# Will this change to a Trainium2 kernel pass its check?

The kernel runs 3 model parts in a row (tinystar, lstm, stablelm) on the 8 cores of one Trainium2 chip. It is written with Tile and Bass and kept as a source tree under src/, which a build step joins into one file. The check builds it, runs it in the instruction-level simulator with the race detector on, and compares the outputs with a reference. The source before the change passes.

## The change

~~~diff
--- a/src/common/norm.py
+++ b/src/common/norm.py
@@ -1,18 +1,17 @@
 from src.common.types import P, Act, Alu
-def stats(s, c, chunks, p, eps):
-    nc = s.lanes.nc
+def stats(s, chunks, p, eps):
     for i, x in enumerate(chunks):
-        s.dve.mark(nc.vector.bn_stats(p.st[:, i, :], x))
-    finish_stats(s, c, p, eps)
-def finish_stats(s, c, p, eps):
+        s.dve.mark(s.lanes.nc.vector.bn_stats(p.st[:, i, :], x))
+    finish_stats(s, p, eps)
+def finish_stats(s, p, eps):
     nc = s.lanes.nc
     s.dve.wait_self()
     s.dve.mark(nc.vector.bn_aggr(p.mv[:], p.st[:]))
     s.dve.wait_self()
-    n = s.dve.mark(nc.vector.tensor_scalar(p.rstd[:], p.mv[:, 1:2], eps, None, Alu.add))
-    s.pool.wait(s.dve, n)
-    n = s.pool.mark(nc.gpsimd.tensor_tensor(p.rstd[:], p.rstd[:], c.minus_half[:], Alu.pow))
-    s.dve.wait(s.pool, n)
+    s.dve.mark(nc.vector.tensor_scalar(p.rstd[:], p.mv[:, 1:2], eps, None, Alu.add))
+    s.done(s.dve, p.st, p.mv, p.rstd)
+def power(lanes, c, p):
+    lanes.nc.gpsimd.tensor_tensor(p.rstd[:], p.rstd[:], c.minus_half[:], Alu.pow)
 def centre(s, out, x, p):
     return s.dve.mark(s.lanes.nc.vector.tensor_scalar(out, x, p.mv[:, 0:1], p.rstd[:, 0:1], Alu.subtract, Alu.mult))
 def turn(s, c, bank, ps, tiles, ready):
--- a/src/common/stream.py
+++ b/src/common/stream.py
@@ -1,7 +1,10 @@
 RING = 10
 class Load:
     def __init__(self, tensor, *copies):
-        self.tensor, self.copies = tensor, copies
+        self.tensor, self.copies, self.names = tensor, copies, [tensor.name]
+    def over(self, *tensors):
+        self.names += [t.name for t in tensors]
+        return self
 class Slots:
     def __init__(self, tensors):
         self.tensors, self.put, self.got = tensors, 0, 0
@@ -31,7 +34,7 @@
         for load in self.loads[self.sent:self.sent + n]:
             lane = self.rings[self.sent % RING]
             s.sp.wait(lane, lane.n)
-            s.claim(s.sp, load.tensor.name)
+            s.claim(s.sp, *load.names)
             for out, in_ in load.copies:
                 s.load(lane, out, in_)
             s.done(lane, load.tensor)
--- a/src/duet.py
+++ b/src/duet.py
@@ -1,3 +1,4 @@
+from src.common import norm
 from src.common.order import Section
 from src.lstm import cell, project, start, steps
 from src.stablelm import attend, heads, load, output
@@ -26,10 +27,11 @@
         return lambda s: project.pair(s, self.arena, self.c, self.ls, i, 7)
     def first_rows(self, s):
         project.first_rows(s, self.arena, self.c, self.ls, 6)
-    def normed(self, s):
-        ready = heads.statistics(s, self.c, self.sl)
-        heads.turned(s, self.arena, self.c, self.sl, ready)
+    def statistics(self, s):
+        heads.statistics(s, self.sl)
         load.own_input(s, self.c, self.sl, self.own[4])
+    def turned(self, s):
+        heads.turned(s, self.arena, self.c, self.sl)
     def qkv(self, part):
         return lambda s: heads.project(s, self.arena, self.c, self.sl, part)
     def spread(self, s):
@@ -40,8 +42,8 @@
             (self.second_drive, self.own_inputs(0), self.turn(2), self.by_step(2), self.by_step(3), self.pump(1)),
             (self.own_inputs(1), self.drive(1, range(4)), self.turn(2), self.pump(1)),
             (self.project(0), self.first_rows, self.turn(2), self.by_step(4), self.pump(1)),
-            (self.by_step(5), self.own_inputs(2), self.drive(2, range(4)), self.turn(2), self.pump(1)),
-            (self.normed, self.by_step(6), self.turn(2), self.pump(1)),
+            (self.by_step(5), self.own_inputs(2), self.drive(2, range(4)), self.statistics, self.turn(2), self.pump(1)),
+            (self.turned, self.by_step(6), self.turn(2), self.pump(1)),
             (self.by_step(7), self.own_inputs(3), self.drive(3, range(4)), self.qkv(0), self.pump(1)),
             (self.qkv(1), self.project(1), self.turn(1), self.pump(1)),
             (self.spread, self.project(2), self.turn(2), self.pump(1)),
@@ -56,14 +58,19 @@
             steps.run(lanes, arena, c, ls, n, self.exchange, pieces)
             if n == 2:
                 self.exchange.gather(sl.x[:], ls.first[:])
+            if n == 3:
+                norm.power(lanes, c, sl)
+            if n == 5:
+                lanes.nc.gpsimd.memset(sl.qx[:], 0.0)
         with Section(lanes, "last_rows") as s:
             self.keys.turn(s, 32 - self.keys.next)
             self.stream.pump(s, len(self.stream.loads) - self.stream.sent)
             self.project(3)(s)
+        for px in sl.px:
+            lanes.nc.gpsimd.memset(px[:], 0.0)
         send_outputs()
         with Section(lanes, "decode") as s:
             d = attend.Decode(s, arena, c, sl)
-            d.prepare()
             for g in range(4):
                 d.scores(g)
             for g in range(4):
--- a/src/lstm/load.py
+++ b/src/lstm/load.py
@@ -15,5 +15,5 @@
     w_own = own(c.pid, ins["lstm_w_o"].rearrange("(k p) (c u) -> p c k u", p=P, c=8)).rearrange("p c k u -> p (c k) u")
     h0 = [Load(t, (t[:], ins["lstm_h0"][:, i * HID // 2:(i + 1) * HID // 2])) for i, t in enumerate(p.h0)]
     return [gate_columns(c.pid, p.w_back, ins["lstm_w_back"]), gate_columns(c.pid, p.w_in, ins["lstm_w_in"]), *h0, Load(p.c0, (p.c0[:], c0)),
-            b_in, Load(p.b_row, (p.b_row[:], b_row)), Load(p.w_own, (p.w_own[:], w_own))]
+            Load(p.b_row, (p.b_row[:], b_row)), b_in, Load(p.w_own, (p.w_own[:], w_own))]
 
--- a/src/schedule.py
+++ b/src/schedule.py
@@ -21,8 +21,10 @@
     keys = stablelm_load.cache(sl.keys, ins["stablelm_k_past"])
     values = stablelm_load.cache(sl.values, ins["stablelm_v_past"])
     w_q, w_k, w_v, w_o = stablelm_load.weights(ins, sl)
-    return [*first, *second[:3], *keys[:2], *second[3:], *lstm_load.loads(ins, c, ls), w_q, w_k, w_v, *keys[2:], *values[:4],
-            w_o, *values[4:]]
+    slots = ts.slots.tensors
+    w_back, w_in, h0a, h0b, c0, *rest = lstm_load.loads(ins, c, ls)
+    start = [w_v.over(slots[6]), w_in.over(slots[0]), w_back.over(slots[1]), h0a.over(slots[0]), h0b.over(slots[1]), c0.over(slots[6]), *rest]
+    return [*first, *second[:3], *keys[:2], *second[3:9], w_q, w_k, *second[9:], *start, *keys[2:], *values[:4], w_o, *values[4:]]
 def run(tc, ins, outs):
     nc = tc.nc
     arena, lanes = Arena(nc), Lanes(tc)
--- a/src/stablelm/attend.py
+++ b/src/stablelm/attend.py
@@ -5,13 +5,6 @@
     def __init__(self, s, arena, c, p):
         self.s, self.nc, self.arena, self.c, self.p = s, s.lanes.nc, arena, c, p
         self.scored, self.turned, self.weighed, self.spreads, self.mixed, self.taken = ({} for _ in range(6))
-    def prepare(self):
-        s, p = self.s, self.p
-        for px in p.px:
-            s.pool.wait_self()
-            s.pool.mark(self.nc.gpsimd.memset(px[:], 0.0))
-        self.cleared = s.pool.n
-        s.done(s.pool, *p.px)
     def scores(self, g):
         s, nc, p = self.s, self.nc, self.p
         ps = self.arena.bank(g)
@@ -56,7 +49,6 @@
         s.dve.mark(nc.vector.tensor_scalar(p.weights[:, g, :], p.weights[:, g, :], col(4), None, Alu.mult))
         s.dve.mark(nc.vector.tensor_tensor(col(5), col(2), col(4), Alu.mult))
         s.dve.wait_self()
-        s.dve.wait(s.pool, self.cleared)
         src = p.weights[:, g, :].rearrange("p (r s k) -> p r s k", r=2, s=2)
         out = p.px[g][:].rearrange("p b r (h s) -> p h r s b", s=2)
         for h in range(HEADS):
--- a/src/stablelm/heads.py
+++ b/src/stablelm/heads.py
@@ -1,14 +1,15 @@
 from src.common import norm
 from src.common.types import P, Act, Alu, Axis
 from src.stablelm.config import BATCH, E, EPS, GROUPS, HALF, HEADS, KT, OWN, PER, ROT
-def statistics(s, c, p):
+def halves(p):
     x = p.x[:].rearrange("b r n -> b (r n)")
-    norm.stats(s, c, [x[:, h * 512:(h + 1) * 512] for h in range(2)], p, EPS)
-    s.done(s.pool, p.rstd, c.minus_half)
-    ready = [norm.centre(s, p.xn[:, h * 512:(h + 1) * 512], x[:, h * 512:(h + 1) * 512], p) for h in range(2)]
-    s.done(s.dve, p.st, p.mv, p.rstd, p.xn, p.x)
-    return ready
-def turned(s, arena, c, p, ready):
+    return [x[:, h * 512:(h + 1) * 512] for h in range(2)]
+def statistics(s, p):
+    norm.stats(s, halves(p), p, EPS)
+    s.done(s.dve, p.x)
+def turned(s, arena, c, p):
+    ready = [norm.centre(s, p.xn[:, h * 512:(h + 1) * 512], x, p) for h, x in enumerate(halves(p))]
+    s.done(s.dve, p.mv, p.rstd, p.xn, p.x)
     for h, lane in enumerate((s.dve, s.act)):
         ps = arena.bank16(6 + h)
         n = norm.turn(s, c, 6 + h, ps, [p.xn[:, k * P:(k + 1) * P] for k in range(4 * h, 4 * h + 4)], ready[h])
@@ -72,8 +73,6 @@
     return k
 def spread(s, arena, c, p, ready):
     nc = s.lanes.nc
-    n = s.pool.mark(nc.gpsimd.memset(p.qx[:], 0.0))
-    s.done(s.pool, p.qx)
     s.pe.wait(s.act, ready)
     for u, (lane, do) in enumerate(((s.dve, nc.vector.tensor_copy), (s.act, nc.scalar.copy))):
         ps = arena.bank16(6 + u)
@@ -82,7 +81,6 @@
             last = nc.tensor.transpose(ps[:, i * P:(i + 1) * P], p.qd[:, 2 * u + i, :], c.ident[:])
         k = s.pe.mark(last)
         lane.wait(s.pe, k)
-        lane.wait(s.pool, n)
         src = ps[:, 0:2 * P].rearrange("p (h b) -> p h b", b=BATCH)
         out = p.qx[:].rearrange("p b (h s) -> p s h b", s=2)
         for t in range(2):
--- a/src/tinystar/attend.py
+++ b/src/tinystar/attend.py
@@ -1,45 +1,50 @@
 from src.common.order import Section
 from src.common.types import P, Act, Alu, Axis
 from src.tinystar.config import E, GROUPS, JT, PER, ROWS, upper
+PASS = (0, 2, 1, 3)
 class Attend:
     def __init__(self, s, arena, c, p, l):
         self.s, self.nc, self.arena, self.c, self.p, self.l = s, s.lanes.nc, arena, c, p, l
-        self.scored, self.topped, self.based, self.turned, self.weighed, self.mixed, self.ended = ({} for _ in range(7))
+        self.scored, self.topped, self.based, self.turned, self.weighed, self.mixed = ({} for _ in range(6))
+        self.rowed, self.inverted, self.ended = ({} for _ in range(3))
+        self.order = [(g, m) for g in range(GROUPS) for m in PASS]
         self.chunks = []
     def keys(self):
         s, nc, p, kvall = self.s, self.nc, self.p, self.p.kvall[self.l]
         by_tile = lambda rows: kvall[rows].rearrange("p r (j i) -> p j r i", i=16)
         out = lambda t, rows, j: t[rows, j:j + 4, :].rearrange("p j (r i) -> p j r i", i=16)
         low, high = slice(0, E), slice(E, P)
-        for j in (0, 4):
-            self.keyed = s.act.mark(nc.scalar.copy(out(p.kt, low, j), by_tile(low)[:, j:j + 4]))
-            n = s.pool.mark(nc.gpsimd.tensor_copy(out(p.vrow, high, j), by_tile(high)[:, j:j + 4]))
-        s.done(s.pool, p.vrow, kvall)
-        s.done(s.act, p.kt, kvall)
-        s.pe.wait(s.pool, n)
+        for t, rows in ((p.kt, low), (p.vrow, high)):
+            for j in (0, 4):
+                n = s.act.mark(nc.scalar.copy(out(t, rows, j), by_tile(rows)[:, j:j + 4]))
+            if t is p.kt:
+                self.keyed = n
+        s.done(s.act, p.kt, p.vrow, kvall)
+        s.pe.wait(s.act, n)
         ps = self.arena.bank16(7)
         for j in range(JT):
             last = nc.tensor.transpose(ps[:, j * E:(j + 1) * E], p.vrow[high, j, :], self.c.ident[high, high])
         n = s.pe.mark(last)
         s.act.wait(s.pe, n)
         self.valued = s.act.mark(nc.scalar.copy(p.vt[:, :, 0:E], ps[:, 0:JT * E].rearrange("p (j e) -> p j e", e=E)))
-    def score(self, g, m):
-        s, nc, p, n = self.s, self.nc, self.p, 4 * g + m
+    def score(self, n):
+        s, nc, p, (g, m) = self.s, self.nc, self.p, self.order[n]
         if n >= 2:
             s.pe.wait(s.dve, self.topped[n - 2])
         lhs = p.qt[0:E, g, m * P:(m + 1) * P]
         keys = p.kvall[self.l][0:E].rearrange("p r (j i) -> p j r i", i=16)
         nj = 2 * m + 2
         for b in range(0, nj, 4):
-            tiles = min(4, nj - b)
-            out, last = self.arena.bank(2 * (n % 2) + b // 4), b + 4 >= nj
+            tiles, last = min(4, nj - b), b + 4 >= nj
+            out = self.arena.bank(b // 4 if m > 1 else 2)
             nc.tensor.matmul(out[:, 0:tiles * P], lhsT=lhs, rhs=keys[:, b:b + tiles], start=True, stop=not last)
         self.scored[n] = s.pe.mark(nc.tensor.matmul(out[:, (tiles - 2) * P:tiles * P], lhsT=self.c.ident[:], rhs=p.mask[:], start=False, stop=True))
-    def top(self, g, m):
-        s, n = self.s, 4 * g + m
+    def top(self, n):
+        s, (g, m) = self.s, self.order[n]
         s.dve.wait(s.pe, self.scored[n])
-        ps = self.arena.bank(2 * (n % 2), 2)[:, 0:(2 * m + 2) * P]
-        self.topped[n] = s.dve.mark(self.nc.vector.reduce_max(self.p.top[:, n:n + 1], ps, axis=Axis.X, negate=True))
+        ps = self.arena.bank(0, 2) if m > 1 else self.arena.bank(2)
+        col = self.p.top[:, 4 * g + m:4 * g + m + 1]
+        self.topped[n] = s.dve.mark(self.nc.vector.reduce_max(col, ps[:, 0:(2 * m + 2) * P], axis=Axis.X, negate=True))
     def chunk(self):
         n = len(self.chunks)
         if n >= 2:
@@ -82,39 +87,66 @@
             if g >= 2:
                 s.pe.wait(s.dve, self.ended[g - 2])
         first = j // 2 * P
-        out = self.arena.bank(6 + g % 2)[:, first:]
+        out = self.arena.bank(6 + g % 2)[0:E + 1, first:]
         self.mixed[g, j] = s.pe.mark(self.nc.tensor.matmul(out, lhsT=p.vt[:, j, :], rhs=p.pt[n % 4][:, 0:512 - first], start=j == 0,
                                                            stop=j == JT - 1, skip_group_check=True))
-    def end(self, g):
+    def invert(self, g):
         s, nc, p = self.s, self.nc, self.p
-        ps, inv = self.arena.bank(6 + g % 2), p.inv[g % 2]
-        s.dve.wait(s.pe, self.mixed[g, JT - 1])
-        s.dve.mark(nc.vector.reciprocal(inv[:], ps[E:P, :]))
+        s.act.wait(s.pe, self.mixed[g, JT - 1])
+        n = s.act.mark(nc.scalar.copy(p.sums[E:E + 1, :], self.arena.bank(6 + g % 2)[E:E + 1, :]))
+        s.pe.wait(s.act, n)
+        if g:
+            s.pe.wait(s.dve, self.inverted[g - 1])
+        ps = self.arena.bank(3)[:, 0:4]
+        for m in range(4):
+            last = nc.tensor.matmul(ps[:, m:m + 1], lhsT=p.sums[E:E + 1, m * P:(m + 1) * P], rhs=p.one[E:E + 1, :], start=m == 0, stop=m == 3,
+                                    skip_group_check=True)
+        n = s.pe.mark(last)
+        s.dve.wait(s.pe, n)
+        self.inverted[g] = s.dve.mark(nc.vector.reciprocal(p.inv[:], ps))
+        if g:
+            s.dve.wait(s.pe, self.rowed[g - 1])
         s.dve.wait_self()
+        for m in range(4):
+            n = s.dve.mark(nc.vector.tensor_scalar(p.diag[:, m, :], self.c.ident[:], p.inv[:, m:m + 1], None, Alu.mult))
+        self.diagonal = n
+    def divide(self, g):
+        s, nc, p = self.s, self.nc, self.p
+        ps = self.arena.bank(6 + g % 2)
+        s.pe.wait(s.dve, self.diagonal)
+        for m in range(4):
+            last = nc.tensor.matmul(ps[E:P, m * P:(m + 1) * P], lhsT=p.ones[:], rhs=p.diag[:, m, :], start=m == 0, stop=m == 3, skip_group_check=True)
+        self.rowed[g] = s.pe.mark(last)
+        s.act.wait(s.pe, self.rowed[g])
+        if g:
+            s.act.wait(s.dve, self.ended[g - 1])
+        s.dve.wait(s.act, s.act.mark(nc.scalar.copy(p.wide[:], ps[E:P, :])))
         view = lambda t: t.rearrange("p (m h i) -> p h m i", h=PER, i=ROWS)
         heads = [upper(4 * g + h) for h in range(PER)]
         for u in sorted({u for u, _ in heads}):
             h0, n = [u for u, _ in heads].index(u), sum(v == u for v, _ in heads)
             k = heads[h0][1]
-            out = p.mix[u * E:(u + 1) * E, k:k + n, :].rearrange("p k (m i) -> p k m i", i=ROWS)
             for i in range(n):
-                self.ended[g] = s.dve.mark(nc.vector.tensor_tensor(out[:, i], view(ps[0:E, :])[:, h0 + i], view(inv[:])[:, h0 + i], Alu.mult))
+                out = p.mix[u * E:(u + 1) * E, k + i, :].rearrange("p (m i) -> p m i", i=ROWS)
+                s.dve.mark(nc.vector.tensor_tensor(out, view(ps[0:E, :])[:, h0 + i], view(p.wide[:])[:, h0 + i], Alu.mult))
+        self.ended[g] = s.dve.n
     def finish(self):
         s, p, (b01, b23, b45, b67) = self.s, self.p, self.arena.pairs
         s.done(s.pe, p.qt, p.kt, p.kvall[self.l], p.vrow, p.vt, p.top, p.mask, p.maskt, self.c.ident, *p.pt, b01, b23, b45, b67)
-        s.done(s.act, p.vt, *p.pt, b45, b67)
-        s.done(s.dve, p.qt, p.mix, p.top, *p.inv, b01, b23, b45, b67)
+        s.done(s.pe, p.sums, p.one, p.ones, p.diag)
+        s.done(s.act, p.vt, p.sums, p.wide, *p.pt, b45, b67)
+        s.done(s.dve, p.qt, p.mix, p.top, p.inv, p.diag, p.wide, b01, b23, b45, b67)
 def run(lanes, arena, c, p, l, stream, loads):
     with Section(lanes, f"attend{l}") as s:
         a = Attend(s, arena, c, p, l)
-        a.score(0, 0)
+        a.score(0)
         s.sp.wait(s.pe, a.scored[0])
         stream.pump(s, loads)
-        a.top(0, 0)
-        for m in range(1, 4):
-            a.score(0, m)
-            a.top(0, m)
-            if m == 1:
+        a.top(0)
+        for n in range(1, 4):
+            a.score(n)
+            a.top(n)
+            if n == 1:
                 a.keys()
         a.base(0)
         for g in range(GROUPS):
@@ -123,12 +155,17 @@
                 a.weigh(g, j)
                 if j:
                     a.mix(g, j - 1)
+                if j == 1 and g:
+                    a.invert(g - 1)
+                if j == 3 and g:
+                    a.divide(g - 1)
                 if j % 2 and g + 1 < GROUPS:
-                    a.score(g + 1, j // 2)
-                    a.top(g + 1, j // 2)
+                    a.score(4 * (g + 1) + j // 2)
+                    a.top(4 * (g + 1) + j // 2)
             if g + 1 < GROUPS:
                 a.base(g + 1)
             a.mix(g, JT - 1)
-            a.end(g)
+        a.invert(GROUPS - 1)
+        a.divide(GROUPS - 1)
         a.finish()
 
--- a/src/tinystar/ffn.py
+++ b/src/tinystar/ffn.py
@@ -42,26 +42,27 @@
     return groups
 def run(lanes, arena, c, p, l, stream, loads):
     pairs = arena.pairs
-    with Section(lanes, f"ffn{l}") as s:
+    with Section(lanes, f"out{l}") as s:
         w_o = p.slots.take()
         residual(s, arena, c, p, l, p.mix, [w_o], 0, lambda k: None)
         p.slots.free(s, w_o)
-        s.done(s.pe, p.mix)
         stream.pump(s, loads[0])
-        norm.finish_stats(s, c, p, EPS)
+        norm.finish_stats(s, p, EPS)
+        s.done(s.pe, p.mix, p.rows[l], c.ones, pairs[1])
+        s.done(s.dve, pairs[1], *p.x)
+    norm.power(lanes, c, p)
+    with Section(lanes, f"ffn{l}") as s:
         tiles = normed(s, arena, c, p, l, G_M, B_M)
         s.done(s.dve, p.mv, p.xn)
-        s.done(s.pool, p.rstd, c.minus_half)
         ups = [p.slots.take() for _ in range(4)]
         groups = up(s, arena, p, l, ups, tiles)
         s.done(s.pe, p.ht, p.xn, pairs[0], pairs[2], pairs[3])
         s.done(s.act, p.ht, p.hid, p.vec[l], pairs[0], pairs[2], pairs[3])
         stream.pump(s, loads[1])
-        s.sp.wait(s.pe, s.pe.n)
-        stream.pump(s, loads[2])
         downs = [p.slots.take() for _ in range(4)]
         residual(s, arena, c, p, l, p.hid, downs, D, lambda k: s.pe.wait(s.act, groups[k // 4]))
         p.slots.free(s, *downs)
         s.done(s.pe, p.hid, p.rows[l], pairs[1], c.ident, c.ones)
-        s.done(s.dve, p.st, p.rstd, p.ht, p.vec[l], pairs[1], pairs[3], *p.x)
+        norm.finish_stats(s, p, EPS)
+        s.done(s.dve, p.ht, p.vec[l], pairs[1], pairs[3], *p.x)
 
--- a/src/tinystar/layers.py
+++ b/src/tinystar/layers.py
@@ -1,12 +1,14 @@
 from src.tinystar import attend, ffn, project, start
 from src.tinystar.config import LAYERS
 def run(lanes, arena, c, p, stream, exchange, ins):
-    start.run(lanes, arena, c, p, stream, ins)
+    gap, vectors = start.run(lanes, arena, c, p, stream, ins)
     for l in range(LAYERS):
         project.run(lanes, arena, c, p, l)
         exchange.gather(p.kvall[l][:], p.kv[:])
         if l == 0:
+            start.later(lanes, arena, c, p, ins, gap, vectors)
+        attend.run(lanes, arena, c, p, l, stream, (7, 8)[l])
+        if l == 0:
             start.second_vectors(lanes, arena, c, p)
-        attend.run(lanes, arena, c, p, l, stream, (7, 6)[l])
-        ffn.run(lanes, arena, c, p, l, stream, ((1, 4, 2), (1, 1, 13))[l])
+        ffn.run(lanes, arena, c, p, l, stream, ((1, 6), (1, 10))[l])
 
--- a/src/tinystar/plan.py
+++ b/src/tinystar/plan.py
@@ -16,13 +16,18 @@
         self.kt = act.take("ts_kt", [E + 1, JT, P], BF16)
         self.kv = act.take("ts_kv", [P, P], BF16)
         self.vrow = act.take("ts_vrow", [P, JT, P], BF16)
-        self.vt = act.take("ts_vt", [P, JT, P], BF16)
+        self.vt = act.take("ts_vt", [P, JT, E + 1], BF16)
         self.st = act.take("ts_st", [P, 2, 6], F32)
         self.mv = act.take("ts_mv", [P, 2], F32)
         self.rstd = act.take("ts_rstd", [P, 1], F32)
         self.top = act.take("ts_top", [P, 12], BF16)
         self.pt = [act.take(f"ts_pt{i}", [P, 512], BF16) for i in range(4)]
-        self.inv = [act.take(f"ts_inv{i}", [E, 512], F32) for i in range(2)]
+        self.sums = act.take("ts_sums", [E + 1, 512], F32)
+        self.one = act.take("ts_one", [E + 1, 1], F32)
+        self.ones = act.take("ts_ones", [P, E], BF16)
+        self.inv = act.take("ts_inv", [P, 4], F32)
+        self.diag = act.take("ts_diag", [P, 4, P], BF16)
+        self.wide = act.take("ts_wide", [E, 512], F32)
         self.mix = act.take("ts_mix", [P, KT, P], BF16)
         self.hid = act.take("ts_hid", [P, FFN // P, P], BF16)
         const = arena.region("const", skip=2048)
--- a/src/tinystar/project.py
+++ b/src/tinystar/project.py
@@ -1,7 +1,7 @@
 from src.common import norm
 from src.common.order import Section
 from src.common.types import P, Act, Alu
-from src.tinystar.config import B_A, B_KV, B_Q, D, E, EPS, G_A, HALF, HEADS, KT, PER, ROWS, SCALE
+from src.tinystar.config import B_A, B_KV, B_Q, D, E, G_A, HALF, HEADS, KT, PER, ROWS, SCALE
 def normed(s, arena, c, p, l, gain, bias):
     vec = p.vec[l]
     ready = norm.centre(s, p.xn[:, 0:HALF], p.x[0][:], p)
@@ -48,14 +48,10 @@
     s.done(s.dve, p.qt, p.vec[l])
     s.done(s.act, p.qt, p.vec[l])
 def run(lanes, arena, c, p, l):
+    norm.power(lanes, c, p)
     with Section(lanes, f"project{l}") as s:
-        if l == 0:
-            norm.stats(s, c, [x[:] for x in p.x], p, EPS)
-        else:
-            norm.finish_stats(s, c, p, EPS)
         tiles = normed(s, arena, c, p, l, G_A, B_A)
-        s.done(s.dve, p.st, p.mv, p.xn, *p.x)
-        s.done(s.pool, p.rstd, c.minus_half)
+        s.done(s.dve, p.mv, p.xn, *p.x)
         keys_values(s, arena, p, l, tiles)
         s.done(s.pe, p.xn, c.ident)
         queries(s, arena, p, l, p.slots.take(), tiles)
--- a/src/tinystar/start.py
+++ b/src/tinystar/start.py
@@ -1,14 +1,18 @@
+from src.common import norm
 from src.common.order import Section
 from src.common.types import F32, P, Alu
 from src.tinystar import load
-from src.tinystar.config import E, HALF, LAYERS, NEG, ROWS
+from src.tinystar.config import E, EPS, HALF, LAYERS, NEG, ROWS
+def constants(nc, p, gap):
+    for g in range(P // ROWS):
+        nc.gpsimd.iota(gap[ROWS * g:ROWS * (g + 1), :], [[-128, 2], [-1, 8], [-8, 16]], base=0, channel_multiplier=8,
+                       allow_small_or_imprecise_dtypes=True)
+    nc.gpsimd.memset(p.vt[:, :, E:E + 1], 1.0)
+    nc.gpsimd.memset(p.one[E:E + 1, :], 1.0)
+    nc.gpsimd.memset(p.ones[:], 1.0)
+    nc.gpsimd.memset(p.kt[E:E + 1, :, :], 1.0)
 def masks(s, arena, c, p, gap):
     nc = s.lanes.nc
-    for g in range(P // ROWS):
-        s.pool.wait_self()
-        n = s.pool.mark(nc.gpsimd.iota(gap[ROWS * g:ROWS * (g + 1), :], [[-128, 2], [-1, 8], [-8, 16]], base=0, channel_multiplier=8,
-                                       allow_small_or_imprecise_dtypes=True))
-    s.dve.wait(s.pool, n)
     s.dve.mark(nc.vector.tensor_scalar(gap[:], gap[:], c.core[:, 0:1], 0.0, Alu.add, Alu.is_ge))
     s.dve.wait_self()
     n = s.dve.mark(nc.vector.tensor_scalar(p.mask[:], gap[:], 1.0, -NEG, Alu.subtract, Alu.mult))
@@ -19,7 +23,6 @@
     n = s.pe.mark(last)
     s.act.wait(s.pe, n)
     s.act.mark(nc.scalar.copy(p.maskt[:].rearrange("p j n -> p (j n)"), ps))
-    s.done(s.pool, gap)
     s.done(s.dve, gap, p.mask, c.core)
     s.done(s.act, p.maskt, arena.pairs[3])
     s.done(s.pe, arena.pairs[3])
@@ -34,16 +37,19 @@
         s.dve.wait(tokens, tokens.n)
         for h in range(2):
             s.dve.mark(nc.vector.tensor_copy(p.x[h][:], p.xn[:, h * HALF:(h + 1) * HALF]))
+        s.dve.wait_self()
+        norm.stats(s, [x[:] for x in p.x], p, EPS)
         s.done(s.dve, p.xn, *p.x)
+        load.vector_columns(s, arena, c, p, 0, 4, vectors[0])
+        s.done(s.pe, arena.pairs[2], c.ident)
+        s.done(s.dve, arena.pairs[2])
+    return gap, vectors
+def later(lanes, arena, c, p, ins, gap, vectors):
+    constants(lanes.nc, p, gap)
+    with Section(lanes, "masks") as s:
         masks(s, arena, c, p, gap)
-        load.vector_columns(s, arena, c, p, 0, 4, vectors[0])
-        for ones in (p.vt[:, :, E:P], p.kt[E:E + 1, :, :]):
-            s.pool.wait_self()
-            s.pool.mark(nc.gpsimd.memset(ones, 1.0))
-        s.done(s.pool, p.vt, p.kt)
         load.vectors(s, ins, p, 1, vectors[1])
-        s.done(s.pe, arena.pairs[2], p.mask, c.ident)
-        s.done(s.dve, arena.pairs[2])
+        s.done(s.pe, p.mask, c.ident)
 def second_vectors(lanes, arena, c, p):
     with Section(lanes, "vectors") as s:
         load.vector_columns(s, arena, c, p, 1, 5, Arrived())
~~~

## Review

The diff moves tile writes such as memset of sl.px, sl.qx and the stream's load order, and resizes tiles taken from arena regions. Where are the regions, and the takes in them, placed over the whole source tree?

~~~text
$ grep -rnE 'region\(|\.take\(|class |skip=' src
src/duet.py:4:class Duet:
src/tinystar/start.py:28:    gap = arena.region("act", skip=36 * 1024).take("gap", [P, 2 * P], F32)
src/tinystar/start.py:52:class Arrived:
src/tinystar/project.py:61:        queries(s, arena, p, l, p.slots.take(), tiles)
src/tinystar/plan.py:4:class Plan:
src/tinystar/plan.py:6:        act = arena.region("act")
src/tinystar/plan.py:7:        self.x = [act.take(f"ts_x{h}", [P, D // 2], F32) for h in range(2)]
src/tinystar/plan.py:8:        self.kvall = [act.take("ts_kvall0", [P, 8, P], BF16)]
src/tinystar/plan.py:9:        self.wkv = [act.take("ts_wkv0", [P, KT, P], BF16)]
src/tinystar/plan.py:10:        act = arena.region("act", skip=12 * 1024)
src/tinystar/plan.py:11:        self.kvall.append(act.take("ts_kvall1", [P, 8, P], BF16))
src/tinystar/plan.py:12:        self.wkv.append(act.take("ts_wkv1", [P, KT, P], BF16))
src/tinystar/plan.py:13:        self.xn = act.take("ts_xn", [P, D], BF16)
src/tinystar/plan.py:14:        self.ht = act.take("ts_ht", [P, KT, P], BF16)
src/tinystar/plan.py:15:        self.qt = act.take("ts_qt", [E + 1, GROUPS, 512], BF16)
src/tinystar/plan.py:16:        self.kt = act.take("ts_kt", [E + 1, JT, P], BF16)
src/tinystar/plan.py:17:        self.kv = act.take("ts_kv", [P, P], BF16)
src/tinystar/plan.py:18:        self.vrow = act.take("ts_vrow", [P, JT, P], BF16)
src/tinystar/plan.py:19:        self.vt = act.take("ts_vt", [P, JT, P], BF16)
src/tinystar/plan.py:20:        self.st = act.take("ts_st", [P, 2, 6], F32)
src/tinystar/plan.py:21:        self.mv = act.take("ts_mv", [P, 2], F32)
src/tinystar/plan.py:22:        self.rstd = act.take("ts_rstd", [P, 1], F32)
src/tinystar/plan.py:23:        self.top = act.take("ts_top", [P, 12], BF16)
src/tinystar/plan.py:24:        self.pt = [act.take(f"ts_pt{i}", [P, 512], BF16) for i in range(4)]
src/tinystar/plan.py:25:        self.inv = [act.take(f"ts_inv{i}", [E, 512], F32) for i in range(2)]
src/tinystar/plan.py:26:        self.mix = act.take("ts_mix", [P, KT, P], BF16)
src/tinystar/plan.py:27:        self.hid = act.take("ts_hid", [P, FFN // P, P], BF16)
src/tinystar/plan.py:28:        const = arena.region("const", skip=2048)
src/tinystar/plan.py:29:        self.mask = const.take("ts_mask", [P, 2 * P], BF16)
src/tinystar/plan.py:30:        self.maskt = const.take("ts_maskt", [P, 2, P], BF16)
src/tinystar/plan.py:31:        self.rows = [const.take(f"ts_rows{l}", [1, 2 * D], BF16) for l in range(LAYERS)]
src/tinystar/plan.py:32:        self.vrows = [const.take(f"ts_vrows{l}", [VECTORS - B_Q, P], BF16) for l in range(LAYERS)]
src/tinystar/plan.py:33:        self.vec16 = [const.take(f"ts_vec16{l}", [P, B_Q], BF16) for l in range(LAYERS)]
src/tinystar/plan.py:34:        self.vec = [const.take(f"ts_vec{l}", [P, VECTORS], F32) for l in range(LAYERS)]
src/tinystar/plan.py:35:        ring = arena.region("ring")
src/tinystar/plan.py:36:        self.slots = Slots([ring.take(f"ts_w{i}", [P, 6, D], BF16) for i in range(7)])
src/tinystar/ffn.py:46:        w_o = p.slots.take()
src/tinystar/ffn.py:55:        ups = [p.slots.take() for _ in range(4)]
src/tinystar/ffn.py:62:        downs = [p.slots.take() for _ in range(4)]
src/tinystar/attend.py:4:class Attend:
(135 lines in all)
~~~

The result placed gap at src/tinystar/start.py line 28 and the other TinyStar tiles in src/tinystar/plan.py lines 6 to 36, with wkv0 before a second region that skips 12 KB, and the ring as seven slots of P by 6 by D; the other models' regions were cut off. The diff puts claims over ring slots in src/schedule.py and memsets of sl.px and sl.qx in src/duet.py; which regions hold those and what defines region, claim and Section?

~~~text
$ grep -rnE 'region\(.*|def claim|def done|class Section|class Arena|\"(sl|st|qx|px|ls)_?[a-z0-9]*\"|def gather|self\.(qx|px|w_in|w_back|h0|c0|w_own|b_row|w_q|w_k|w_v|weights) =' src
src/tinystar/start.py:28:    gap = arena.region("act", skip=36 * 1024).take("gap", [P, 2 * P], F32)
src/tinystar/start.py:30:    with Section(lanes, "start") as s:
src/tinystar/plan.py:6:        act = arena.region("act")
src/tinystar/plan.py:10:        act = arena.region("act", skip=12 * 1024)
src/tinystar/plan.py:28:        const = arena.region("const", skip=2048)
src/tinystar/plan.py:35:        ring = arena.region("ring")
src/schedule.py:37:    vectors = lanes.dma("sl_vectors")
src/schedule.py:40:        with Section(lanes, "sl_small") as s:
src/schedule.py:42:        with Section(lanes, "sl_columns") as s:
src/common/arena.py:23:class Arena:
src/common/arena.py:31:    def region(self, name, skip=0):
src/common/order.py:28:class Section:
src/common/order.py:40:    def done(self, lane, *tensors, at=None):
src/common/order.py:44:    def claim(self, lane, *what):
src/common/consts.py:7:        region = arena.region("const")
src/common/consts.py:12:        scratch = arena.region("ring")
src/common/exchange.py:13:    def gather(self, every, mine, pattern="R p f -> S p R f"):
src/lstm/plan.py:5:        early = arena.region("act", skip=3072)
src/lstm/plan.py:7:        act = arena.region("act", skip=12 * 1024)
src/lstm/plan.py:9:        self.h0t = act.take("ls_h0t", [P, KT, SEQS], BF16)
src/lstm/plan.py:11:        self.xown = act.take("ls_xown", [P, STEPS, SEQS], BF16)
src/lstm/plan.py:14:        self.gate = act.take("ls_gate", [P, 4, SEQS], F32)
src/lstm/plan.py:15:        self.prod = act.take("ls_prod", [P, 2, SEQS], F32)
src/lstm/plan.py:16:        self.xsend = act.take("ls_xsend", [P, STEPS, FT, PER], BF16)
src/lstm/plan.py:17:        self.yt = act.take("ls_yt", [P, 2, SEQS], BF16)
src/lstm/plan.py:18:        self.y1 = act.take("ls_y1", [SEQS, STEPS, P], BF16)
src/lstm/plan.py:19:        self.y0 = arena.region("act", skip=46080).take("y0", [P, FT * P], BF16)
src/lstm/plan.py:20:        const = arena.region("const", skip=11 * 1024)
src/lstm/plan.py:21:        self.w_own = const.take("ls_w_own", [P, KT, P], BF16)
src/lstm/plan.py:24:        self.w_in = arena.region("ring").take("ls_w_in", [P, KT, 4 * P], BF16)
src/lstm/plan.py:25:        self.w_back = arena.region("ring", skip=9 * 1024).take("ls_w_back", [P, KT, 4 * P], BF16)
src/lstm/plan.py:26:        self.h0 = [arena.region("ring", skip=(8 + 9 * i) * 1024).take(f"ls_h0{i}", [SEQS, HID // 2], BF16) for i in range(2)]
src/lstm/plan.py:27:        late = arena.region("ring", skip=62 * 1024)
src/lstm/plan.py:28:        self.c0 = late.take("ls_c0", [SEQS, P], BF16)
src/lstm/plan.py:29:        self.b_row = late.take("ls_b_row", [1, P], BF16)
src/lstm/plan.py:30:        self.first = late.take("ls_first", [P, P], BF16)
src/stablelm/plan.py:7:        const = arena.region("const", skip=14 * KB + 512)
src/stablelm/plan.py:8:        self.rows = const.take("sl_rows", [2 * KT, P], BF16)
src/stablelm/plan.py:9:        self.vec = const.take("sl_vec", [P, 2 * KT], F32)
src/stablelm/plan.py:10:        self.bias = const.take("sl_bias", [1, 3 * OWN], BF16)
(76 lines in all)
~~~

Arena is at src/common/arena.py line 23; Section, done and claim start at lines 28, 40 and 44 of src/common/order.py; LSTM's c0 sits at 62 KB of the ring. How do done and claim order accesses, and how does a section end relative to engine code outside it?

~~~text
$ cat -n src/common/order.py | sed -n '1,80p'
1	class Lane:
2	    def __init__(self, engine, sem):
3	        self.engine, self.sem, self.n, self.seen = engine, sem, 0, {}
4	    def mark(self, inst, by=1):
5	        inst.then_inc(self.sem, by)
6	        self.n += by
7	        return self.n
8	    def wait(self, other, n):
9	        if n > self.seen.get(other, 0):
10	            self.engine.wait_ge(other.sem, n)
11	            self.seen[other] = n
12	    def wait_self(self):
13	        self.wait(self, self.n)
14	class Lanes:
15	    def __init__(self, tc):
16	        nc = tc.nc
17	        self.tc, self.nc = tc, nc
18	        self.pe = Lane(nc.tensor, tc.alloc_semaphore("lane_pe"))
19	        self.act = Lane(nc.scalar, tc.alloc_semaphore("lane_act"))
20	        self.dve = Lane(nc.vector, tc.alloc_semaphore("lane_dve"))
21	        self.pool = Lane(nc.gpsimd, tc.alloc_semaphore("lane_pool"))
22	        self.sp = Lane(nc.sync, None)
23	        self.dmas = []
24	    def dma(self, name):
25	        lane = Lane(None, self.tc.alloc_semaphore(name))
26	        self.dmas.append(lane)
27	        return lane
28	class Section:
29	    def __init__(self, lanes, name):
30	        self.lanes, self.name, self.keys, self.credits, self.arrivals = lanes, name, {}, {}, {}
31	        self.pe, self.act, self.dve, self.pool, self.sp = lanes.pe, lanes.act, lanes.dve, lanes.pool, lanes.sp
32	    def _all(self):
33	        return [self.pe, self.act, self.dve, self.pool, self.sp, *self.lanes.dmas]
34	    def __enter__(self):
35	        for lane in self._all():
36	            lane.n, lane.seen = 0, {}
37	        self.guard = self.lanes.tc.tile_critical(name=self.name, done=self.keys)
38	        self.guard.__enter__()
39	        return self
40	    def done(self, lane, *tensors, at=None):
41	        self.keys.setdefault((lane.sem, lane.n if at is None else at), []).extend(t[:] for t in tensors)
42	    def give(self, what, lane, n=None):
43	        self.credits.setdefault(what, []).append((lane, lane.n if n is None else n))
44	    def claim(self, lane, *what):
45	        for one in what:
46	            for other, n in self.credits.pop(one, ()):
47	                lane.wait(other, n)
48	    def arrived(self, lane, tensor):
49	        if tensor.name in self.arrivals:
50	            lane.wait(*self.arrivals[tensor.name])
51	    def load(self, lane, out, in_, *tensors, engine=None):
52	        n = lane.mark((engine or self.lanes.nc.sync).dma_start(out=out, in_=in_), 16)
53	        if tensors:
54	            self.done(lane, *tensors)
55	        return n
56	    def __exit__(self, *args):
57	        if args[0] is None:
58	            for lane in self._all():
59	                if lane.n:
60	                    self.keys.setdefault((lane.sem, lane.n), [])
61	        return self.guard.__exit__(*args)
~~~

The previous grep showed that sl tiles begin at line 8 of src/stablelm/plan.py. At which byte offsets do the StableLM weights, st, mv, rstd, qx and px lie, and with whom do they share a region?

~~~text
$ cat -n src/stablelm/plan.py | sed -n '1,50p'
1	from src.common.types import BF16, F32, P
2	from src.stablelm.config import BATCH, CHUNK, GROUPS, HALF, HEADS, KT, OWN, PER, ROT, RUN
3	KB = 1024
4	VALUES = (("ring", 18 * KB), ("ring", 27 * KB), ("ring", 36 * KB), ("ring", 45 * KB), ("raw", 0), ("raw", 8 * KB), ("ring", 54 * KB), ("ring", 0))
5	class Plan:
6	    def __init__(self, arena):
7	        const = arena.region("const", skip=14 * KB + 512)
8	        self.rows = const.take("sl_rows", [2 * KT, P], BF16)
9	        self.vec = const.take("sl_vec", [P, 2 * KT], F32)
10	        self.bias = const.take("sl_bias", [1, 3 * OWN], BF16)
11	        self.cs16 = const.take("sl_cs16", [P, 4, ROT], BF16)
12	        self.cs = const.take("sl_cs", [P, 4, ROT], F32)
13	        self.stack = const.take("sl_stack", [P, OWN // HEADS], BF16)
14	        self.place = const.take("sl_place", [P, PER], F32)
15	        self.quarter = const.take("sl_quarter", [P, GROUPS], F32)
16	        raw = arena.region("raw")
17	        self.w = [raw.take(f"sl_w{n}", [P, KT, OWN], BF16) for n in "qk"]
18	        self.w.append(arena.region("ring", skip=54 * KB).take("sl_wv", [P, KT, OWN], BF16))
19	        self.w_o = arena.region("ring", skip=9 * KB).take("sl_w_o", [P, KT, OWN], BF16)
20	        keys = arena.region("keys")
21	        self.keys = [keys.take(f"sl_k{i}", [P, CHUNK, RUN], BF16) for i in range(BATCH // CHUNK)]
22	        self.values = [arena.region(name, skip=skip).take(f"sl_v{i}", [P, CHUNK, RUN], BF16) for i, (name, skip) in enumerate(VALUES)]
23	        early = arena.region("act")
24	        self.x = early.take("sl_x", [P, 8, P], BF16)
25	        self.xown = early.take("sl_xown", [P, OWN], BF16)
26	        self.st = early.take("sl_st", [P, 2, 6], F32)
27	        self.mv = early.take("sl_mv", [P, 2], F32)
28	        self.rstd = early.take("sl_rstd", [P, 1], F32)
29	        self.stat = early.take("sl_stat", [P, 8, GROUPS], F32)
30	        early = arena.region("act", skip=3 * KB)
31	        self.qkv = early.take("sl_qkv", [P, 3 * OWN], F32)
32	        self.rot = early.take("sl_rot", [P, 2, 8 * 2 * ROT], F32)
33	        self.qd = early.take("sl_qd", [P, HEADS, P], BF16)
34	        self.qx = early.take("sl_qx", [P, BATCH, 8], BF16)
35	        self.xn = arena.region("act", skip=43904).take("sl_xn", [P, HALF], BF16)
36	        late = arena.region("act", skip=12 * KB)
37	        self.turned = late.take("sl_turned", [P, GROUPS, P], F32)
38	        self.weights = late.take("sl_weights", [P, GROUPS, P], BF16)
39	        self.px = [late.take(f"sl_px{g}", [P, PER, 2, 8], BF16) for g in range(GROUPS)]
40	        self.y2all = late.take("sl_y2all", [P, 8, OWN], BF16)
41	        self.ht = arena.region("act", skip=26112).take("sl_ht", [P, KT, P], BF16)
42	        late = arena.region("act", skip=26112)
43	        self.m1 = late.take("sl_m1", [P, HEADS, P], BF16)
44	        self.mix32 = late.take("sl_mix32", [P, OWN], F32)
45	        self.mixb = late.take("sl_mixb", [P, OWN], BF16)
46	        self.mixt = [late.take(f"sl_mixt{i}", [P, 2, P // 2], BF16) for i in range(2)]
47	        self.y2 = late.take("sl_y2", [P, OWN], BF16)
48	        self.conv = late.take("sl_conv", [P, 2, P], F32)
49	        self.mixall = late.take("sl_mixall", [P, 8, 2, P], BF16)
~~~

Section.done publishes a lane count per tensor and exit adds empty keys; claim waits only on credits given in the same section. StableLM px is taken, behind turned and weights, from the act region that starts at 12 KB, and qx, behind qkv, rot and qd, from the one that starts at 3 KB. Now the memory class: does Arena place named tensors over the same bytes with tracking by address, and how large is each region?

~~~text
$ cat -n src/common/arena.py | sed -n '1,60p'
1	from src.common.types import BF16, F32, P, U8
2	KB = 1024
3	SIZES = {F32: 4, BF16: 2, U8: 1}
4	REGIONS = {
5	    "const": (0, 17 * KB),
6	    "act": (17 * KB, 47616),
7	    "ring": (17 * KB + 47616, 63 * KB),
8	    "raw": (80 * KB + 47616, 16 * KB),
9	    "keys": (96 * KB + 47616, 64 * KB),
10	}
11	END = 160 * KB + 47616
12	class Region:
13	    def __init__(self, arena, name, start, size):
14	        self.arena, self.name, self.at, self.end = arena, name, start, start + size
15	    def take(self, name, shape, dtype):
16	        size = SIZES[dtype]
17	        for n in shape[1:]:
18	            size *= n
19	        at = self.at
20	        self.at += -(-size // 32) * 32
21	        assert self.at <= self.end, f"{name} ends {self.at - self.end} bytes behind region {self.name}"
22	        return self.arena.place(name, shape, dtype, at)
23	class Arena:
24	    def __init__(self, nc):
25	        self.nc = nc
26	        self.base = -(-nc.sbuf_base // 32) * 32
27	        self.slab = nc.alloc_sbuf_tensor("arena", [P, END + 32], U8)
28	        self.pairs = [nc.alloc_psum_tensor(f"banks{2 * i}{2 * i + 1}", [P, 1024], F32) for i in range(4)]
29	    def place(self, name, shape, dtype, at):
30	        return self.nc.alloc_sbuf_tensor_at(name, list(shape), dtype, offset=self.base + at)
31	    def region(self, name, skip=0):
32	        start, size = REGIONS[name]
33	        return Region(self, name, start + skip, size - skip)
34	    def bank(self, i, n=1):
35	        first = i % 2 * 512
36	        return self.pairs[i // 2][:, first:first + 512 * n]
37	    def bank16(self, i, n=1):
38	        return self.bank(i, n).bitcast(BF16)
~~~

The plan puts wv at 54 KB in the ring and LSTM c0 at 62 KB. The diff replaces the load order in src/schedule.py with over() names; which loads, which stream credits and which sections precede and follow them?

~~~text
$ cat -n src/schedule.py | sed -n '1,70p'
1	from src.common.arena import Arena
2	from src.common.consts import Consts
3	from src.common.exchange import Exchange
4	from src.common.order import Lanes, Section
5	from src.common.stream import Stream
6	from src.common.types import BF16, P
7	from src.duet import Duet
8	from src.lstm import load as lstm_load
9	from src.lstm.config import SEQS, STEPS
10	from src.lstm.plan import Plan as LstmPlan
11	from src.stablelm import load as stablelm_load
12	from src.stablelm.keys import Keys
13	from src.stablelm.plan import Plan as StablelmPlan
14	from src.tinystar import layers as tinystar
15	from src.tinystar import load as tinystar_load
16	from src.tinystar.config import D
17	from src.tinystar.plan import Plan as TinystarPlan
18	SENDS = 2 + STEPS + STEPS + 1 + 2 + 2 + 1
19	def all_loads(ins, c, ts, ls, sl):
20	    first, second = tinystar_load.loads(ins, ts, 0), tinystar_load.loads(ins, ts, 1)
21	    keys = stablelm_load.cache(sl.keys, ins["stablelm_k_past"])
22	    values = stablelm_load.cache(sl.values, ins["stablelm_v_past"])
23	    w_q, w_k, w_v, w_o = stablelm_load.weights(ins, sl)
24	    return [*first, *second[:3], *keys[:2], *second[3:], *lstm_load.loads(ins, c, ls), w_q, w_k, w_v, *keys[2:], *values[:4],
25	            w_o, *values[4:]]
26	def run(tc, ins, outs):
27	    nc = tc.nc
28	    arena, lanes = Arena(nc), Lanes(tc)
29	    ts, ls, sl = TinystarPlan(arena), LstmPlan(arena), StablelmPlan(arena)
30	    y0all = nc.dram_tensor("y0all", [P, 8, D], BF16)
31	    y1all = nc.dram_tensor("y1all", [SEQS, 8, STEPS * P], BF16)
32	    c = Consts(lanes, arena)
33	    stream = Stream(lanes)
34	    stream.add(all_loads(ins, c, ts, ls, sl))
35	    keys = Keys(lanes, arena, c, sl)
36	    buffers = [*(t[:] for t in (*ts.kvall, *ls.xt, *ls.state, sl.x, sl.mixall, sl.y2all)), y0all[:, :, :], y1all[:, :, :]]
37	    vectors = lanes.dma("sl_vectors")
38	    with Exchange(tc, SENDS, buffers) as exchange:
39	        tinystar.run(lanes, arena, c, ts, stream, exchange, ins)
40	        with Section(lanes, "sl_small") as s:
41	            stablelm_load.small(s, ins, sl, vectors)
42	        with Section(lanes, "sl_columns") as s:
43	            stablelm_load.columns(s, arena, c, sl, 4)
44	        def send_outputs():
45	            exchange.gather(y0all[:, :, :], ls.y0[:])
46	            exchange.gather(y1all[:, :, :], ls.y1[:].rearrange("b s u -> b (s u)"))
47	            nc.sync.dma_start(out=outs[0].rearrange("(i c) d -> i c d", c=8), in_=y0all[:, :, :])
48	            for n in range(STEPS):
49	                rows = outs[1][n * SEQS:(n + 1) * SEQS, :].rearrange("b (r u) -> b r u", u=P)
50	                nc.sync.dma_start(out=rows, in_=y1all[:, :, n * P:(n + 1) * P])
51	        Duet(lanes, arena, c, ls, sl, keys, stream, exchange).run(ts.x, send_outputs)
52	    nc.sync.dma_start(out=outs[2][:, :], in_=sl.y2all[:].rearrange("b r n -> b (r n)"))
~~~

The diff adds Load.over and claims several names in pump. What do Slots.take, Slots.free and Stream do with arrivals and credits around those claims?

~~~text
$ cat -n src/common/stream.py | sed -n '1,50p'
1	RING = 10
2	class Load:
3	    def __init__(self, tensor, *copies):
4	        self.tensor, self.copies = tensor, copies
5	class Slots:
6	    def __init__(self, tensors):
7	        self.tensors, self.put, self.got = tensors, 0, 0
8	    def free(self, s, *tensors):
9	        s.done(s.pe, *tensors)
10	        for t in tensors:
11	            s.give(t.name, s.pe)
12	    def load(self, view):
13	        self.put += 1
14	        t = self.tensors[(self.put - 1) % len(self.tensors)]
15	        return Load(t, (t[:], view))
16	    def halves(self, low, high):
17	        load = self.load(low)
18	        half = load.tensor.shape[0] // 2
19	        return Load(load.tensor, (load.tensor[0:half], low), (load.tensor[half:], high))
20	    def take(self):
21	        self.got += 1
22	        return self.tensors[(self.got - 1) % len(self.tensors)]
23	class Stream:
24	    def __init__(self, lanes):
25	        self.lanes = lanes
26	        self.rings = [lanes.dma(f"ring{i}") for i in range(RING)]
27	        self.loads, self.sent = [], 0
28	    def add(self, loads):
29	        self.loads += loads
30	    def pump(self, s, n=1):
31	        for load in self.loads[self.sent:self.sent + n]:
32	            lane = self.rings[self.sent % RING]
33	            s.sp.wait(lane, lane.n)
34	            s.claim(s.sp, load.tensor.name)
35	            for out, in_ in load.copies:
36	                s.load(lane, out, in_)
37	            s.done(lane, load.tensor)
38	            s.arrivals[load.tensor.name] = (lane, lane.n)
39	            self.sent += 1
~~~

The diff splits the ffn section and drops the sp wait on pe before the last pump. Which slots does the old ffn free, with what credit, and what does residual read and count?

~~~text
$ cat -n src/tinystar/ffn.py | sed -n '1,68p'
1	from src.common import norm
2	from src.common.order import Section
3	from src.common.types import P, Act, Alu
4	from src.tinystar.config import B_M, B_UP, D, EPS, FFN, G_M, HALF, KT
5	from src.tinystar.project import normed
6	UP_BANKS = (4, 5, 0, 1, 4, 5)
7	def residual(s, arena, c, p, l, lhs, weights, row, ready):
8	    nc, n = s.lanes.nc, 6 * len(weights)
9	    for h in range(2):
10	        cols, out = slice(h * HALF, (h + 1) * HALF), arena.bank(2 + h)[:, 0:HALF]
11	        for k in range(n):
12	            ready(k)
13	            s.arrived(s.pe, weights[k // 6])
14	            nc.tensor.matmul(out, lhsT=lhs[:, k, :], rhs=weights[k // 6][:, k % 6, cols], start=k == 0, stop=False)
15	        bias = p.rows[l][:, row + cols.start:row + cols.stop]
16	        m = s.pe.mark(nc.tensor.matmul(out, lhsT=c.ones[:, 0:P], rhs=bias, start=False, stop=True))
17	        s.dve.wait(s.pe, m)
18	        s.dve.mark(nc.vector.tensor_tensor(p.x[h][:], p.x[h][:], out, Alu.add))
19	        s.dve.wait_self()
20	        s.dve.mark(nc.vector.bn_stats(p.st[:, h, :], p.x[h][:]))
21	def up(s, arena, p, l, weights, tiles):
22	    nc, groups = s.lanes.nc, []
23	    for g, bank in enumerate(UP_BANKS):
24	        if g >= 4:
25	            s.pe.wait(s.act, groups[g - 4])
26	        for i in range(4):
27	            t = 4 * g + i
28	            w = weights[t // 6][:, :, t % 6::6]
29	            for k in range(KT):
30	                s.pe.wait(*tiles[k])
31	                last = nc.tensor.matmul(arena.bank(bank)[:, i * P:(i + 1) * P], lhsT=w[:, k, :], rhs=p.ht[:, k, :], start=k == 0, stop=k == KT - 1)
32	            if i == 3 or t % 6 == 5:
33	                n = s.pe.mark(last)
34	            if t % 6 == 5:
35	                p.slots.free(s, weights[t // 6])
36	        s.act.wait(s.pe, n)
37	        for i in range(4):
38	            t = 4 * g + i
39	            n = s.act.mark(nc.scalar.activation(p.hid[:, t, :], arena.bank(bank)[:, i * P:(i + 1) * P], Act.Gelu_apprx_tanh,
40	                                                bias=p.vec[l][:, B_UP + t:B_UP + t + 1]))
41	        groups.append(n)
42	    return groups
43	def run(lanes, arena, c, p, l, stream, loads):
44	    pairs = arena.pairs
45	    with Section(lanes, f"ffn{l}") as s:
46	        w_o = p.slots.take()
47	        residual(s, arena, c, p, l, p.mix, [w_o], 0, lambda k: None)
48	        p.slots.free(s, w_o)
49	        s.done(s.pe, p.mix)
50	        stream.pump(s, loads[0])
51	        norm.finish_stats(s, c, p, EPS)
52	        tiles = normed(s, arena, c, p, l, G_M, B_M)
53	        s.done(s.dve, p.mv, p.xn)
54	        s.done(s.pool, p.rstd, c.minus_half)
55	        ups = [p.slots.take() for _ in range(4)]
56	        groups = up(s, arena, p, l, ups, tiles)
57	        s.done(s.pe, p.ht, p.xn, pairs[0], pairs[2], pairs[3])
58	        s.done(s.act, p.ht, p.hid, p.vec[l], pairs[0], pairs[2], pairs[3])
59	        stream.pump(s, loads[1])
60	        s.sp.wait(s.pe, s.pe.n)
61	        stream.pump(s, loads[2])
62	        downs = [p.slots.take() for _ in range(4)]
63	        residual(s, arena, c, p, l, p.hid, downs, D, lambda k: s.pe.wait(s.act, groups[k // 4]))
64	        p.slots.free(s, *downs)
65	        s.done(s.pe, p.hid, p.rows[l], pairs[1], c.ident, c.ones)
66	        s.done(s.dve, p.st, p.rstd, p.ht, p.vec[l], pairs[1], pairs[3], *p.x)
~~~

Slots 0, 1 and 6 gain claims by w_in, w_back and w_v, and all ring loads share the sync queue, so c0 and b_row at 62 KB follow w_v's wait. Open hazards: px is cleared before send_outputs reads y1, and qx after step 5; gap at 36 KB now meets wide; start flags in bank 3; count of loads. Which LSTM bytes lie under px (in the act region from 12 KB) and qx (in the one from 3 KB)?

~~~text
$ cat -n src/lstm/plan.py | sed -n '1,32p'
1	from src.common.types import BF16, F32, P
2	from src.lstm.config import FT, HID, KT, PER, SEQS, STEPS
3	class Plan:
4	    def __init__(self, arena):
5	        early = arena.region("act", skip=3072)
6	        self.xt = [early.take(f"ls_xt{n}", [P, 8, FT * PER], BF16) for n in range(STEPS)]
7	        act = arena.region("act", skip=12 * 1024)
8	        self.state = [act.take(f"ls_state{i}", [P, 2, KT, SEQS], BF16) for i in range(4)]
9	        self.h0t = act.take("ls_h0t", [P, KT, SEQS], BF16)
10	        self.xs = [act.take(f"ls_xs{i}", [P, 2, FT, SEQS], BF16) for i in range(4)]
11	        self.xown = act.take("ls_xown", [P, STEPS, SEQS], BF16)
12	        self.send = [act.take(f"ls_send{i}", [P, SEQS], BF16) for i in range(2)]
13	        self.cell = [act.take(f"ls_cell{i}", [P, SEQS], F32) for i in range(2)]
14	        self.gate = act.take("ls_gate", [P, 4, SEQS], F32)
15	        self.prod = act.take("ls_prod", [P, 2, SEQS], F32)
16	        self.xsend = act.take("ls_xsend", [P, STEPS, FT, PER], BF16)
17	        self.yt = act.take("ls_yt", [P, 2, SEQS], BF16)
18	        self.y1 = act.take("ls_y1", [SEQS, STEPS, P], BF16)
19	        self.y0 = arena.region("act", skip=46080).take("y0", [P, FT * P], BF16)
20	        const = arena.region("const", skip=11 * 1024)
21	        self.w_own = const.take("ls_w_own", [P, KT, P], BF16)
22	        self.b_in = const.take("ls_b_in", [1, 4 * P], BF16)
23	        self.b_own = const.take("ls_b_own", [P, 1], F32)
24	        self.w_in = arena.region("ring").take("ls_w_in", [P, KT, 4 * P], BF16)
25	        self.w_back = arena.region("ring", skip=9 * 1024).take("ls_w_back", [P, KT, 4 * P], BF16)
26	        self.h0 = [arena.region("ring", skip=(8 + 9 * i) * 1024).take(f"ls_h0{i}", [SEQS, HID // 2], BF16) for i in range(2)]
27	        late = arena.region("ring", skip=62 * 1024)
28	        self.c0 = late.take("ls_c0", [SEQS, P], BF16)
29	        self.b_row = late.take("ls_b_row", [1, P], BF16)
30	        self.first = late.take("ls_first", [P, P], BF16)
~~~

LSTM xt tiles start at act 3072, where qkv, rot, qd and qx also lie; state and later tiles run from 12 KB, under px. The sizes and the last reads decide it. What are SEQS, STEPS, PER, ROT, HEADS, GROUPS and OWN, and in which duet piece is each xt last read?

~~~text
$ grep -rnE '^[A-Z0-9, ]*\b(STEPS|SEQS|FT|KT|PER|ROT|HEADS|GROUPS|OWN|BATCH|HALF|HID)\b[A-Z0-9, ]* = |\bxt\b|for n, pieces|enumerate\((plan|self)|\(self\..*self\.pump|def (drive|own_inputs|by_step|project|second_drive)|project\.(own|drive|inputs|pair)|y1\[' src
src/duet.py:13:    def drive(self, i, quarters, step=(0, 1)):
src/duet.py:15:    def second_drive(self, s):
src/duet.py:18:    def by_step(self, n):
src/duet.py:20:    def own_inputs(self, i):
src/duet.py:23:            project.own_columns(s, self.c, self.ls, i, self.own[i])
src/duet.py:25:    def project(self, i):
src/duet.py:26:        return lambda s: project.pair(s, self.arena, self.c, self.ls, i, 7)
src/duet.py:40:            (self.second_drive, self.own_inputs(0), self.turn(2), self.by_step(2), self.by_step(3), self.pump(1)),
src/duet.py:41:            (self.own_inputs(1), self.drive(1, range(4)), self.turn(2), self.pump(1)),
src/duet.py:42:            (self.project(0), self.first_rows, self.turn(2), self.by_step(4), self.pump(1)),
src/duet.py:43:            (self.by_step(5), self.own_inputs(2), self.drive(2, range(4)), self.turn(2), self.pump(1)),
src/duet.py:44:            (self.normed, self.by_step(6), self.turn(2), self.pump(1)),
src/duet.py:45:            (self.by_step(7), self.own_inputs(3), self.drive(3, range(4)), self.qkv(0), self.pump(1)),
src/duet.py:46:            (self.qkv(1), self.project(1), self.turn(1), self.pump(1)),
src/duet.py:47:            (self.spread, self.project(2), self.turn(2), self.pump(1)),
src/duet.py:55:        for n, pieces in enumerate(self.pieces()):
src/tinystar/config.py:2:TOKENS, D, HEADS, E, FFN = 1024, 768, 12, 64, 3072
src/tinystar/config.py:3:KT = D // 128
src/tinystar/config.py:8:HALF = D // 2
src/tinystar/config.py:9:GROUPS, PER = 3, 4
src/schedule.py:36:    buffers = [*(t[:] for t in (*ts.kvall, *ls.xt, *ls.state, sl.x, sl.mixall, sl.y2all)), y0all[:, :, :], y1all[:, :, :]]
src/schedule.py:46:            exchange.gather(y1all[:, :, :], ls.y1[:].rearrange("b s u -> b (s u)"))
src/common/types.py:6:GROUPS = [list(range(CORES))]
src/lstm/config.py:1:STEPS, SEQS, HID = 8, 96, 1024
src/lstm/config.py:2:KT = HID // 128
src/lstm/config.py:3:FT = 6
src/lstm/start.py:29:    exchange.gather(p.xt[n][:], p.xsend[:, n].rearrange("p f b -> p (f b)"))
src/lstm/project.py:23:    s.give(bank, s.act, s.act.mark(nc.scalar.copy(p.y1[:, 2 * i:2 * i + 2, :].rearrange("p t u -> p (t u)"), ps)))
src/lstm/cell.py:5:def by_step(s, lane, p, i, t):
src/lstm/cell.py:6:    src = p.xt[2 * i + t]
src/lstm/cell.py:12:def drive(s, arena, c, p, i, quarters, steps=(0, 1)):
src/lstm/plan.py:6:        self.xt = [early.take(f"ls_xt{n}", [P, 8, FT * PER], BF16) for n in range(STEPS)]
src/stablelm/config.py:1:BATCH, D, HEADS, E, PAST = 128, 2048, 4, 64, 128
src/stablelm/config.py:2:HALF = D // 2
src/stablelm/config.py:3:KT = D // 128
src/stablelm/config.py:4:OWN = HEADS * E
src/stablelm/config.py:6:GROUPS, PER = 4, 32
src/stablelm/config.py:8:ROT = 8
src/stablelm/heads.py:22:def project(s, arena, c, p, part):
~~~

SEQS is 96, STEPS 8, OWN 256 and ROT 8. qx covers act 8192 to 10240, over xt4, xt5 and xt6, and their by_step pieces precede index 5. px covers 15360 to 19456, inside state; y1 lies at 41856, clear. In src/tinystar/attend.py, which banks do chunk, base, weigh and mix use against scores in 0 to 2 and sums in 3?

~~~text
$ cat -n src/tinystar/attend.py | sed -n '26,104p'
26	    def score(self, g, m):
27	        s, nc, p, n = self.s, self.nc, self.p, 4 * g + m
28	        if n >= 2:
29	            s.pe.wait(s.dve, self.topped[n - 2])
30	        lhs = p.qt[0:E, g, m * P:(m + 1) * P]
31	        keys = p.kvall[self.l][0:E].rearrange("p r (j i) -> p j r i", i=16)
32	        nj = 2 * m + 2
33	        for b in range(0, nj, 4):
34	            tiles = min(4, nj - b)
35	            out, last = self.arena.bank(2 * (n % 2) + b // 4), b + 4 >= nj
36	            nc.tensor.matmul(out[:, 0:tiles * P], lhsT=lhs, rhs=keys[:, b:b + tiles], start=True, stop=not last)
37	        self.scored[n] = s.pe.mark(nc.tensor.matmul(out[:, (tiles - 2) * P:tiles * P], lhsT=self.c.ident[:], rhs=p.mask[:], start=False, stop=True))
38	    def top(self, g, m):
39	        s, n = self.s, 4 * g + m
40	        s.dve.wait(s.pe, self.scored[n])
41	        ps = self.arena.bank(2 * (n % 2), 2)[:, 0:(2 * m + 2) * P]
42	        self.topped[n] = s.dve.mark(self.nc.vector.reduce_max(self.p.top[:, n:n + 1], ps, axis=Axis.X, negate=True))
43	    def chunk(self):
44	        n = len(self.chunks)
45	        if n >= 2:
46	            self.s.pe.wait(*self.chunks[n - 2])
47	        return self.arena.bank(4 + n % 2)
48	    def base(self, g):
49	        s, nc, p = self.s, self.nc, self.p
50	        ps = self.chunk()[E:E + 1, :]
51	        s.pe.wait(s.dve, self.topped[4 * g + 3])
52	        for m in range(4):
53	            last = nc.tensor.matmul(ps[:, m * P:(m + 1) * P], lhsT=p.top[:, 4 * g + m:4 * g + m + 1], rhs=self.c.ident[:], start=m == 0,
54	                                    stop=m == 3, skip_group_check=True)
55	        n = s.pe.mark(last)
56	        s.dve.wait(s.pe, n)
57	        self.based[g] = s.dve.mark(nc.vector.tensor_copy(p.qt[E:E + 1, g, :], ps))
58	        self.chunks.append((s.dve, self.based[g]))
59	    def turn(self, g, j):
60	        s, nc, p = self.s, self.nc, self.p
61	        first = j // 2 * P
62	        ps = self.chunk()[:, 0:512 - first]
63	        s.pe.wait(s.act, self.keyed)
64	        s.pe.wait(s.dve, self.based[g])
65	        nc.tensor.matmul(ps, lhsT=p.kt[:, j, :], rhs=p.qt[:, g, first:], start=True, stop=False)
66	        self.turned[g, j] = s.pe.mark(nc.tensor.matmul(ps[:, 0:P], lhsT=self.c.ident[:], rhs=p.maskt[:, j % 2, :], start=False, stop=True))
67	        self.chunks.append(None)
68	    def weigh(self, g, j):
69	        s, p, n = self.s, self.p, 8 * g + j
70	        bank = 4 + (len(self.chunks) - 1) % 2
71	        s.act.wait(s.pe, self.turned[g, j])
72	        if n >= 4:
73	            s.act.wait(s.pe, self.mixed[divmod(n - 4, 8)])
74	        cols = 512 - j // 2 * P
75	        self.weighed[g, j] = s.act.mark(self.nc.scalar.activation(p.pt[n % 4][:, 0:cols], self.arena.bank(bank)[:, 0:cols], Act.Exp))
76	        self.chunks[-1] = (s.act, self.weighed[g, j])
77	    def mix(self, g, j):
78	        s, p, n = self.s, self.p, 8 * g + j
79	        s.pe.wait(s.act, self.weighed[g, j])
80	        if j == 0:
81	            s.pe.wait(s.act, self.valued)
82	            if g >= 2:
83	                s.pe.wait(s.dve, self.ended[g - 2])
84	        first = j // 2 * P
85	        out = self.arena.bank(6 + g % 2)[:, first:]
86	        self.mixed[g, j] = s.pe.mark(self.nc.tensor.matmul(out, lhsT=p.vt[:, j, :], rhs=p.pt[n % 4][:, 0:512 - first], start=j == 0,
87	                                                           stop=j == JT - 1, skip_group_check=True))
88	    def end(self, g):
89	        s, nc, p = self.s, self.nc, self.p
90	        ps, inv = self.arena.bank(6 + g % 2), p.inv[g % 2]
91	        s.dve.wait(s.pe, self.mixed[g, JT - 1])
92	        s.dve.mark(nc.vector.reciprocal(inv[:], ps[E:P, :]))
93	        s.dve.wait_self()
94	        view = lambda t: t.rearrange("p (m h i) -> p h m i", h=PER, i=ROWS)
95	        heads = [upper(4 * g + h) for h in range(PER)]
96	        for u in sorted({u for u, _ in heads}):
97	            h0, n = [u for u, _ in heads].index(u), sum(v == u for v, _ in heads)
98	            k = heads[h0][1]
99	            out = p.mix[u * E:(u + 1) * E, k:k + n, :].rearrange("p k (m i) -> p k m i", i=ROWS)
100	            for i in range(n):
101	                self.ended[g] = s.dve.mark(nc.vector.tensor_tensor(out[:, i], view(ps[0:E, :])[:, h0 + i], view(inv[:])[:, h0 + i], Alu.mult))
102	    def finish(self):
103	        s, p, (b01, b23, b45, b67) = self.s, self.p, self.arena.pairs
104	        s.done(s.pe, p.qt, p.kt, p.kvall[self.l], p.vrow, p.vt, p.top, p.mask, p.maskt, self.c.ident, *p.pt, b01, b23, b45, b67)
~~~

The base matmuls on line 53 use the same m==0 start in banks 4 and 5 as the new bank 3 group, and chunk stays in 4 and 5, mix in 6 and 7, so the scores in banks 0 to 2 and the sums in bank 3 share no bank with them. The new pump numbers sum to 33 against 35, so two later key chunks reach the duet late. How many loads does start send, and which chunk does each keys.turn read?

~~~text
$ grep -rnE 'pump\(|self\.next|def cache|CHUNK|self\.turn = |def turn\(self|def loads|return \[|Load\(|slots\.(load|halves)|\.keys\[' src
src/duet.py:9:    def turn(self, n):
src/duet.py:11:    def pump(self, n):
src/duet.py:12:        return lambda s: self.stream.pump(s, n)
src/duet.py:40:            (self.second_drive, self.own_inputs(0), self.turn(2), self.by_step(2), self.by_step(3), self.pump(1)),
src/duet.py:41:            (self.own_inputs(1), self.drive(1, range(4)), self.turn(2), self.pump(1)),
src/duet.py:42:            (self.project(0), self.first_rows, self.turn(2), self.by_step(4), self.pump(1)),
src/duet.py:43:            (self.by_step(5), self.own_inputs(2), self.drive(2, range(4)), self.turn(2), self.pump(1)),
src/duet.py:44:            (self.normed, self.by_step(6), self.turn(2), self.pump(1)),
src/duet.py:45:            (self.by_step(7), self.own_inputs(3), self.drive(3, range(4)), self.qkv(0), self.pump(1)),
src/duet.py:46:            (self.qkv(1), self.project(1), self.turn(1), self.pump(1)),
src/duet.py:47:            (self.spread, self.project(2), self.turn(2), self.pump(1)),
src/duet.py:61:            self.stream.pump(s, len(self.stream.loads) - self.stream.sent)
src/tinystar/start.py:32:        stream.pump(s, 2)
src/tinystar/ffn.py:50:        stream.pump(s, loads[0])
src/tinystar/ffn.py:59:        stream.pump(s, loads[1])
src/tinystar/ffn.py:61:        stream.pump(s, loads[2])
src/tinystar/attend.py:59:    def turn(self, g, j):
src/tinystar/attend.py:112:        stream.pump(s, loads)
src/tinystar/load.py:10:    return Load(p.wkv[l], (p.wkv[l][:, :, 0:E], view("tinystar_w_k")), (p.wkv[l][:, :, E:P], view("tinystar_w_v")))
src/tinystar/load.py:43:    loads = [p.slots.load(view("tinystar_w_q")), p.slots.halves(w_o[0], w_o[1])]
src/tinystar/load.py:44:    return loads + [p.slots.load(up[:, :, b * D:(b + 1) * D]) for b in range(4)] + [p.slots.load(down[b]) for b in range(4)]
src/tinystar/load.py:45:def loads(ins, p, l):
src/tinystar/load.py:46:    return [key_value_weights(ins, p, l), *blocks(ins, p, l)]
src/schedule.py:24:    return [*first, *second[:3], *keys[:2], *second[3:], *lstm_load.loads(ins, c, ls), w_q, w_k, w_v, *keys[2:], *values[:4],
src/common/stream.py:15:        return Load(t, (t[:], view))
src/common/stream.py:19:        return Load(load.tensor, (load.tensor[0:half], low), (load.tensor[half:], high))
src/common/stream.py:30:    def pump(self, s, n=1):
src/common/order.py:33:        return [self.pe, self.act, self.dve, self.pool, self.sp, *self.lanes.dmas]
src/lstm/load.py:7:    return Load(w, *((w[:, :, q * P:(q + 1) * P], view[:, g, bass.ds(pid, 1), :, :].rearrange("p c k u -> p (c k) u")) for q, g in enumerate(GATES)))
src/lstm/load.py:10:def loads(ins, c, p):
src/lstm/load.py:12:    b_in = Load(p.b_in, *((p.b_in[:, q * P:(q + 1) * P], bias[:, g, bass.ds(c.pid, 1), :].rearrange("o c u -> o (c u)")) for q, g in enumerate(GATES)))
src/lstm/load.py:16:    h0 = [Load(t, (t[:], ins["lstm_h0"][:, i * HID // 2:(i + 1) * HID // 2])) for i, t in enumerate(p.h0)]
src/lstm/load.py:17:    return [gate_columns(c.pid, p.w_back, ins["lstm_w_back"]), gate_columns(c.pid, p.w_in, ins["lstm_w_in"]), *h0, Load(p.c0, (p.c0[:], c0)),
src/lstm/load.py:18:            b_in, Load(p.b_row, (p.b_row[:], b_row)), Load(p.w_own, (p.w_own[:], w_own))]
src/build.py:152:        return [x.decode() for x in lines]
src/stablelm/config.py:7:CHUNK = 16
src/stablelm/plan.py:2:from src.stablelm.config import BATCH, CHUNK, GROUPS, HALF, HEADS, KT, OWN, PER, ROT, RUN
src/stablelm/plan.py:21:        self.keys = [keys.take(f"sl_k{i}", [P, CHUNK, RUN], BF16) for i in range(BATCH // CHUNK)]
src/stablelm/plan.py:22:        self.values = [arena.region(name, skip=skip).take(f"sl_v{i}", [P, CHUNK, RUN], BF16) for i, (name, skip) in enumerate(VALUES)]
src/stablelm/attend.py:2:from src.stablelm.config import CHUNK, E, GROUPS, HEADS, OWN, PER, SCALE
(57 lines in all)
~~~

Start sends 2 loads, so new totals are 9, 10, 16, 24, 25 and 35, and each TinyStar slot arrives in the section that takes it or an earlier one. Those lines did not show which chunk keys.turn reads; with 13 turns in the duet's pieces and CHUNK 16 it is likely late enough. Does the changed kernel pass the check?

## Verdict

1. Stream: loads move earlier and the ring overlays claim slots. up frees slots 5, 6, 0 and 1 in ffn1 (ffn.py:35) before the pump of 10. down3 claims slot 5, w_v slot 6, w_in and h0a slot 0, w_back and h0b slot 1. c0 and b_row at 62 KB follow w_v's wait on sp (stream.py:31-39). The dropped pe wait is thereby replaced.
2. Counts: 2+7+1+6+8+1+10=35. Slots 3 and 4 are claimed in ffn0 from ups, slot 4 again in out1 from w_o. The duet starts two key chunks behind; keys.turn was not read, so this stays open, likely harmless.
3. px (act 15360-19456) misses y1 (41856 on); it covers states, used before the memset. qx (8192-10240) covers xt4 to xt6, whose by_step pieces end at index 4; the memset follows index 5.
4. Norm: statistics at index 3, power after it, turned at index 4; the gather of sl.x follows index 2.
5. Attend: PASS alternates bank 2 and banks 0-1, guarded by topped[n-2]. Bank 3 holds only the sums turned into columns, whose reciprocal goes to p.inv, guarded by inverted. sums, diag and wide are ordered through mixed, rowed and ended. The start flags follow base, lines 52-54.
6. gap (36864 on) meets wide and mix, both first written in attend, after the masks section.
7. The greatest risk is slot reuse in ffn1; the claims close it. The bf16 rounding of the inverse sums is open, likely within tolerance.

Forecast: passes.

## The check

~~~text
tile_stack_tinystar_lstm_stablelm.py: 32 modules, 1441 lines
Relative error of output 0 in the simulator: 4.693e-03
Relative error of output 1 in the simulator: 4.931e-03
Relative error of output 2 in the simulator: 6.080e-03
1 passed
~~~

## What the pass rests on

The changed kernel passed, with relative errors near 5e-03, so the bf16 inverse stayed within tolerance. The trace put most weight on slot reuse in ffn1. Does w_in's claim on slot 0 alone keep its load behind the last matmul of the third up block?

In ffn1 w_in covers ring bytes 0 to 8 KB, the first 8 of the 9 KB of TinyStar slot 0, which holds the third up block. Its over(slots[0]) is what makes sp wait for the pe count given at t=17. Without it the load follows only w_v's wait for slot 6, given at t=11, since h0a claims slot 0 later in the queue. The load of w_in should then overwrite slot 0 with nothing ordering it after the matmuls of t=12 to 17, a data race.

~~~diff
--- a/src/schedule.py
+++ b/src/schedule.py
@@ -23,7 +23,7 @@
     w_q, w_k, w_v, w_o = stablelm_load.weights(ins, sl)
     slots = ts.slots.tensors
     w_back, w_in, h0a, h0b, c0, *rest = lstm_load.loads(ins, c, ls)
-    start = [w_v.over(slots[6]), w_in.over(slots[0]), w_back.over(slots[1]), h0a.over(slots[0]), h0b.over(slots[1]), c0.over(slots[6]), *rest]
+    start = [w_v.over(slots[6]), w_in, w_back.over(slots[1]), h0a.over(slots[0]), h0b.over(slots[1]), c0.over(slots[6]), *rest]
     return [*first, *second[:3], *keys[:2], *second[3:9], w_q, w_k, *second[9:], *start, *keys[2:], *values[:4], w_o, *values[4:]]
 def run(tc, ins, outs):
     nc = tc.nc
~~~

The build passes. The simulator stops with a RaceCondition between the DMA write of ls_w_in and a tensor engine read of ts_w0 in ffn1, or likely with a conflicting-bytes read of ts_w0 if the bytes land first.

~~~text
tile_stack_tinystar_lstm_stablelm.py: 32 modules, 1441 lines
E   concourse.bass_interp.WorkerRaceCondition: Worker process crashed during simulation: 1 (exit code 1), 2 (exit code 1), 3 (exit code 1), 4 (exit code 1), 5 (exit code 1), 6 (exit code 1), 7 (exit code 1), 8 (exit code 1)
E   Worker 1 raised bass_rust.RaceCondition: Single-core race (core 0)
E   WRITE(timed_kernel/ls_w_in_171) without proper synchronization with prior op READ(timed_kernel/ts_w0_133) which is PE instruction #699, but this WRITE is only synchronized with PE instructions through #698. The current op is SDMA packets on HWDGE queue of SP (qSPDynamicHW) engines 0,1,2,3,4,5,6,7,8,9,10,11,12,13,14,15 (#33 on engine 0).
E   Prior Instruction I-1730 :  PE Matmult wait:S[ring8]>=32 out=[dt.float32@banks01_set+512:[[1024, 128], [1, 128]]] in=[dt.bfloat16@timed_kernel/ts_ht_101_set:[[768, 128], [1, 128]], dt.bfloat16@timed_kernel/ts_w0_133_set:[[4608, 128], [6, 128]]] start_tensor_calc=True stop_tensor_calc=False tile_size=(128, 128) tile_position=(0, 0)  layer=timed_kernel
E   Current Instruction I-1823 :  SP DMACopy wait:S[ring8]>=32 out=[dt.bfloat16@timed_kernel/ls_w_in_171_set:[[4096, 128], [512, 8], [1, 128]], R64[SP_bcreg0_lo:SP_bcreg0_hi]] in=[dt.bfloat16@lstm_w_in_set:R[SP_tmp_5141][[4096, 128], [524288, 8], [1, 128]], R64[SP_bcreg0_lo:SP_bcreg0_hi]] queue=qSPDynamicHW mode=Copy oob_is_err=True cce_op=AluOpType.bypass single_packet=False ant_dge_precooked=True  update:S[ring7]+=16 layer=timed_kernel
E   Prior READ AP: PhysicalAccessPattern(ap=[[4608, 128], [6, 128]], offset=0, dtype=dt.bfloat16, dynamic_ap_info=None, memref='timed_kernel/ts_w0_133', memsetref='timed_kernel/ts_w0_133_set', shape_register=None, bass_ap=None)
E   Current WRITE AP: PhysicalAccessPattern(ap=[[4096, 128], [512, 8], [1, 128]], offset=0, dtype=dt.bfloat16, dynamic_ap_info=None, memref='timed_kernel/ls_w_in_171', memsetref='timed_kernel/ls_w_in_171_set', shape_register=None, bass_ap=None)
E   Shadow view of prior READ:837
E   Shadow view of current WRITE:928
E   Prior Instruction Traceback:
E     File "test_sim_stack_tinystar_lstm_stablelm.py", line 1161, in test_tile_stack_tinystar_lstm_stablelm
E       _rtest()
E     File "test_sim_stack_tinystar_lstm_stablelm.py", line 867, in test_tile_stack_tinystar_lstm_stablelm
E       _ret = tile_stack_tinystar_lstm_stablelm_kernel(tc, ins, outs)
E     File "src/main.py:9, in tile_stack_tinystar_lstm_stablelm_kernel
E       schedule__run(tc, ins, outs)
E     File "src/schedule.py:41, in schedule__run
E       tinystar_layers__run(lanes, arena, c, ts, stream, exchange, ins)
E     File "src/tinystar/layers.py:13, in tinystar_layers__run
E       tinystar_ffn__run(lanes, arena, c, p, l, stream, ((1, 6), (1, 10))[l])
E     File "src/tinystar/ffn.py:58, in tinystar_ffn__run
E       groups = tinystar_ffn__up(s, arena, p, l, ups, tiles)
E     File "src/tinystar/ffn.py:31, in tinystar_ffn__up
E       last = nc.tensor.matmul(arena.bank(bank)[:, i * common_types__P:(i + 1) * common_types__P], lhsT=w[:, k, :], rhs=p.ht[:, k, :], start=k == 0, stop=k == tinystar_config__KT - 1)
E   Current Instruction Traceback:
E     File "test_sim_stack_tinystar_lstm_stablelm.py", line 1161, in test_tile_stack_tinystar_lstm_stablelm
E       _rtest()
E     File "test_sim_stack_tinystar_lstm_stablelm.py", line 867, in test_tile_stack_tinystar_lstm_stablelm
E       _ret = tile_stack_tinystar_lstm_stablelm_kernel(tc, ins, outs)
E     File "src/main.py:9, in tile_stack_tinystar_lstm_stablelm_kernel
E       schedule__run(tc, ins, outs)
E     File "src/schedule.py:41, in schedule__run
E       tinystar_layers__run(lanes, arena, c, ts, stream, exchange, ins)
E     File "src/tinystar/layers.py:13, in tinystar_layers__run
E       tinystar_ffn__run(lanes, arena, c, p, l, stream, ((1, 6), (1, 10))[l])
E     File "src/tinystar/ffn.py:61, in tinystar_ffn__run
E       stream.pump(s, loads[1])
E     File "src/common/stream.py:39, in pump
E       s.load(lane, out, in_)
E     File "src/common/order.py:52, in load
E       n = lane.mark((engine or self.lanes.nc.sync).dma_start(out=out, in_=in_), 16)
E   caused by RuntimeError: in instruction I-1823: OpDebugInfo(OpDebugInfoData { op_name: None, tensorizer_id: None, filename: Some("tile_stack_tinystar_lstm_stablelm.py"), lineno: Some(101), bass_funcname: Some("common_order__Section.load"), kernel_name: Some("test_tile_stack_tinystar_lstm_stablelm:timed_kernel"), 
E   (The other workers' errors are in this exception's `raised`, and on stderr.)
1 failed
~~~

## Why

In ffn1 of the changed kernel, `ls_w_in` is loaded over bytes of slot 0 (`ts_w0`), which `up`'s matmuls read in the same section. `w_in.over(slots[0])` in src/schedule.py makes `pump` claim the credit from `slots.free`, so sync waits on `lane_pe` for slot 0's last matmul. Without that name the simulator reported a RaceCondition: the `ls_w_in` write was synchronized with PE instructions only through #698, while #699 reads `ts_w0`. This isolates that one claim; the runs do not isolate the other `over` names, the bank choices, the memsets or the split norm.

In these runs, the load of `ls_w_in` held where sync had first waited for a `lane_pe` count covering `up`'s last read of slot 0, and failed where it had waited only for an earlier count.

Read before the verdict: src/common/order.py:1-80, src/stablelm/plan.py:1-50, src/common/arena.py:1-60, src/schedule.py:1-70, src/common/stream.py:1-50, src/tinystar/ffn.py:1-68, src/lstm/plan.py:1-32, src/tinystar/attend.py:26-104.
